# Will this change to a Trainium2 kernel pass its check?

The kernel runs 3 model parts in a row (pythia, phi, minicpm) on the 8 cores of one Trainium2 chip. It is written with Tile and Bass and kept as a source tree under src/, which a build step joins into one file. The check builds it, runs it in the instruction-level simulator with the race detector on, and compares the outputs with a reference. The source before the change passes.

## The change

~~~diff
--- a/src/minicpm/loads.py
+++ b/src/minicpm/loads.py
@@ -3,7 +3,7 @@
 from src.common.stream import Load
 from src.common.transpose import as_row, load_columns
 from src.common.weights import Sliced, model_slices
-from src.minicpm.config import B, C, KT_F, ROW_COS, ROW_GC, ROW_SIN, WD_CUTS, WD_EARLY, WQ_CUTS
+from src.minicpm.config import B, BL, C, KT_F, ROW_COS, ROW_GC, ROW_SIN, WD_CUTS, WD_EARLY, WQ_CUTS
 FLIGHT = 4
 def load_small(k):
     rows = k.rows
@@ -34,15 +34,16 @@
     w_kv = Load(k.wkv, (k.wkv[:], model_slices(k.ins["w_kv"], 0, 20)))
     k.stream.run("front", [w_q[0], w_uk, w_kv, *w_q[1:]])
 def load_cache(k):
-    loads = [_rot(k, 0), _latents(k, 0), _latents(k, 1), _rot(k, 1), _latents(k, 2), _latents(k, 3)]
-    k.stream.run("cache", loads)
+    k.lat = [*k.lat_first]
+    k.stream.run("cache", [_rot(k, 0), _latents(k, 0), _latents(k, 1), _rot(k, 1), _latents(k, 2)])
+def load_last(k):
+    k.lat.append(k.lat_last)
+    w_o = k.ins["w_o"].rearrange("(j q c) n -> q j (c n)", j=4, c=5)
+    loads = [Load(k.wo, (k.wo[:, j].rearrange("p c n -> p (c n)"), w_o[:, j])) for j in range(4)]
+    k.stream.run("latents3", [_latents(k, BL - 1), *loads])
 def load_absorbed(k, after):
     w_uv = k.ins["w_uv"].rearrange("(p k) h e -> p (k h e)", p=P)
     k.stream.run("absorbed", _cut(k.wuv, k.wuv[:].rearrange("p k h e -> p (k h e)"), w_uv, 5), after, FLIGHT)
-def load_w_o(k, after):
-    w_o = k.ins["w_o"].rearrange("(j q c) n -> q j (c n)", j=4, c=5)
-    loads = [Load(k.wo, (k.wo[:, j].rearrange("p c n -> p (c n)"), w_o[:, j])) for j in range(4)]
-    k.stream.run("w_o", loads, after)
 def _down(k, tiles, first):
     src = k.ins["w_down"][0 : KT_F * P, :].rearrange("(p t) n -> p t n", p=P)
     return [Load(tile_, (tile_[:], src[:, t : t + 1])) for t, tile_ in enumerate(tiles, first)]
--- a/src/minicpm/plan.py
+++ b/src/minicpm/plan.py
@@ -27,11 +27,12 @@
     live("phi.v", "query", wq=[[P, (b - a) * HL * HQ] for a, b in WQ_CUTS.cuts], wkv=[P, KD, KV])
     live("phi.v", "head", gain=[B, NL])
     live("phi.v", "head", wuk=[P, 2, HL * HE], rows=[1, ROW_END])
-    live("phi.down", "keys", rot=[[P, 32, ROT]] * 2)
+    live("phi.v", "keys", rot=[[P, 32, ROT]] * 2)
     live("phi.out", "mix", wuv=[P, 2, H, HE])
-    live("query", "mix", wo=[P, 4, 5, NL])
+    live("phi.down", "mix", wo=[P, 4, 5, NL])
     live("keys", "ffn", wg=WG_CUTS.tiles(FL, 2))
-    live("phi.down", "attention", lat=[[P, ST, C]] * BL)
+    live("phi.v", "attention", lat_first=[[P, ST, C]] * (BL - 1))
+    live("phi.down", "attention", lat_last=[P, ST, C])
     live("phi.down", "query", wukt=[HE, HL, 2, P], rope=[P, ROT], sel4=[P, BL])
     live("phi.down", "query", F32, cs=[P, 2], nsin=[P, 1], m7=[P, 2], eps_x=[P, 1])
     live("phi.down", "head", sq=[B, 2, B])
--- a/src/minicpm/queries.py
+++ b/src/minicpm/queries.py
@@ -28,7 +28,6 @@
     k.exchange.send("x", parts, tracked=True, repeat="R p f -> S (R p) f")
     k.exchange.arrive("x", k.recv_odd)
     copy(k, "v", k.xs[:], rows)
-    return k.exchange.cc.last_trigger
 def rms_of_x(k):
     acc = k.ps[AT.rms][:, 0:1]
     for g in range(4):
--- a/src/phi/plan.py
+++ b/src/phi/plan.py
@@ -19,7 +19,7 @@
     live("up", "qk", F32, copies=2, shifts=[P, GROUP, T])
     live("head", "up", s16=[[P, 2, NT]] * 2)
     live("head", "up", bup=[P, JT])
-    live("head", "v", wqk=WQKV_CUTS.tiles(NQ, 2))
+    live("head", "qk", wqk=WQKV_CUTS.tiles(NQ, 2))
     live("head", "v", wv=WQKV_CUTS.tiles(NQ), cos=[P, NT, ROT], sin=[P, NT, ROT])
     live("up", "v", hT=[P, KD, T])
     live("up", "minicpm.query", wdown_first=[[P, D]] * DOWN_EARLY)
--- a/src/phi/weave.py
+++ b/src/phi/weave.py
@@ -81,9 +81,9 @@
     prepare()
     fill = woven_chunks(k, 1)
     fill(9)
-    sent = hand_on(finish_first(k))
+    hand_on(finish_first(k))
     fill()
     fill = woven_chunks(k, 2)
     fill(8)
-    return sent, fill
+    return fill
 
--- a/src/schedule.py
+++ b/src/schedule.py
@@ -45,16 +45,16 @@
         phi_weave.qk(phi)
         stage("phi.v", minicpm_loads.load_small, minicpm)
         minicpm_loads.load_front(minicpm)
+        minicpm_loads.load_cache(minicpm)
+        phi.stream.flush(late=True)
         phi_weave.v(phi)
-        phi.stream.flush(late=True)
-        stage("phi.down", minicpm_loads.load_cache, minicpm)
+        stage("phi.down", minicpm_loads.load_last, minicpm)
         phi_weave.down(phi, lambda: minicpm_weave.begin(minicpm))
         stage("phi.out", minicpm_loads.load_absorbed, minicpm, phi.exchange.settle())
         prepare = lambda: minicpm_weave.prepare(minicpm)
         hand_on = lambda y: minicpm_queries.hand_on_x(minicpm, y[0:minicpm_config.B, :])
-        sent, fill = stage("minicpm.head", phi_weave.out, phi, prepare, hand_on)
-        stage("minicpm.query", minicpm_loads.load_w_o, minicpm, sent)
-        minicpm_weave.query(minicpm, fill, lambda: phi_down.last_chunks(phi))
+        fill = stage("minicpm.head", phi_weave.out, phi, prepare, hand_on)
+        stage("minicpm.query", minicpm_weave.query, minicpm, fill, lambda: phi_down.last_chunks(phi))
         phi_down.send_rest(phi)
         stage("minicpm.keys", minicpm_weave.keys, minicpm)
         stage("minicpm.attention", minicpm_weave.attention, minicpm)
~~~

## Review

The diff alone is known so far; it edits the live ranges of rot, lat, wo and wqk in two plan files. What does src/minicpm/plan.py declare for each tile?

~~~text
$ cat -n src/minicpm/plan.py | sed -n '1,80p'
1	from types import SimpleNamespace
2	from src.common.arena import Lives
3	from src.common.base import D, F32, KD, N_CORES, NL, P
4	from src.minicpm.config import (
5	    B, BL, C, FL, H, HE, HL, HQ, KT_F, KV, NB, REM, ROT, ROW, ROW_END, ST, WD_EARLY, WG_CUTS, WQ_CUTS, X_TILES,
6	)
7	AT = SimpleNamespace(
8	    rows=6, w_uk=(7, 5), turned_x=(3, 4), rms=5, queries=(2, 6), new=7, turned_queries=3, absorbed=(3, 4), rope=5,
9	    rot=((6, 7), (5, 5)), early_keys=(((2, 3), (4, 5)), ((0, 1), (2, 3))), new_rows=(6, 7),
10	    received=(4, 0, 1), scores=((0, 1, 2, 3), (4, 5, 6, 7)), late_keys=((4, 5), (6, 7)), new_columns=7, new_scores=7,
11	    weights=(((0, 1), (2, 3)), ((1, 3), (4, 5), (1, 3))), context=(0, 2), inverse=(2, 6),
12	    mixed=(0, 1, 2), turned_mix=(7, 0, 1, 3, 4), w_o=(2, 6), turned_x2=(3, 4),
13	    gate_up=5, squares=7, turned_hid=(0, 1, 3, 4), shares=(2, 7, 0), out=6,
14	)
15	IDLE = dict(
16	    latents=(0, 1), queries=(4, 2), received=(2, 1), keys_2a=(6, 1), keys_2b=(4, 1),
17	    keys_3a=(6, 1), tail=(3, 1), context=(2, 1), before_fetch=(5, 4), mix=(2, 8), w_o=(1, 1), x2=(0, 8),
18	    activation=(2, 4),
19	    hid=(2, 1), shares=(0, 6),
20	)
21	def plan():
22	    live = Lives("minicpm")
23	    live.banks(ps=(1, 5, 0, 4, 2, 3, 6, 7))
24	    live("phi.qk", "keys", kvrecv=[P, KV])
25	    live("phi.qk", "ffn", recv_even=[P, HL * ROW], recv_odd=[P, 2 * X_TILES * B])
26	    live("phi.out", "mix", xs=[B, NL])
27	    live("phi.v", "query", wq=[[P, (b - a) * HL * HQ] for a, b in WQ_CUTS.cuts], wkv=[P, KD, KV])
28	    live("phi.v", "head", gain=[B, NL])
29	    live("phi.v", "head", wuk=[P, 2, HL * HE], rows=[1, ROW_END])
30	    live("phi.down", "keys", rot=[[P, 32, ROT]] * 2)
31	    live("phi.out", "mix", wuv=[P, 2, H, HE])
32	    live("query", "mix", wo=[P, 4, 5, NL])
33	    live("keys", "ffn", wg=WG_CUTS.tiles(FL, 2))
34	    live("phi.down", "attention", lat=[[P, ST, C]] * BL)
35	    live("phi.down", "query", wukt=[HE, HL, 2, P], rope=[P, ROT], sel4=[P, BL])
36	    live("phi.down", "query", F32, cs=[P, 2], nsin=[P, 1], m7=[P, 2], eps_x=[P, 1])
37	    live("phi.down", "head", sq=[B, 2, B])
38	    live("phi.down", "ffn", s4=[P, B])
39	    live("phi.down", "keys", sel=[P, BL, 64])
40	    live("phi.down", "keys", F32, mask=[P, N_CORES], sm=[P, ROT], cm=[P, KV])
41	    live("phi.down", "attention", idp=[P, 2, H], gcb=[P, C], qe=[P, 2, BL, 64], qr=[P, BL, 64])
42	    live("head", "head", scaled=[B, NL], squares=[B, NL])
43	    live("head", "head", F32, ssum=[B, 1])
44	    live("head", "query", xturned=[B, 2, X_TILES, B])
45	    live("query", "query", qpart=[P, HL * HQ], qt=[HQ, HL * B])
46	    live("query", "query", F32, rx=[P, 1])
47	    live("query", "keys", qsend=[B, HL * ROW], kvsend=[P, KV])
48	    live("keys", "keys", F32, nrow=[P, KV], nturn=[P, ROT])
49	    live("keys", "keys", dexp=[P, N_CORES, KV], junk=[P, C])
50	    live("keys", "attention", F32, ssq=[P, 2], rst=[P, 2])
51	    live("keys", "attention", nlat=[P, 2, C + ROT])
52	    live("query", "attention", rott=[P, BL * 4, P])
53	    live("keys", "attention", copies=3, kt=[P, ST, P, 2])
54	    live("keys", "ffn", gmt=[P, 1, KD])
55	    live("attention", "attention", ncol=[P, 2, 6], pm=[P, 8, P, 2], ptw=[[P, 2, 8, H, 2]] * 2, dg=[[P, 2, H]] * 2)
56	    live("attention", "attention", F32, snew=[P, 2], mx=[[P, 4]] * 2, m4=[[P, 1]] * 2, nb=[[P, 1]] * 2)
57	    live("attention", "attention", F32, sums=[[P, 5]] * 2, total=[[P, 1]] * 2, rs=[[P, 1]] * 2, rsb=[[P, 2, H]] * 2)
58	    live("attention", "mix", ctxt=[P, 2, BL, H])
59	    live("mix", "mix", mixrow=[P, 640], mixt=[P, 5, 4, B], x2s=[B, KD, B])
60	    live("mix", "ffn", part=[P, NL])
61	    live("mix", "ffn", F32, gz=[P, 224])
62	    live("mix", "ffn", wdr=[REM, D], wd_late=[[P, 1, D]] * (KT_F - WD_EARLY))
63	    live("keys", "ffn", wd_early=[[P, 1, D]] * WD_EARLY)
64	    live("ffn", "ffn", h2t=[P, KD, B], sq2=[P, KD, B], psend=[P, N_CORES, NB], sqs=[P, B], hid=[P, 224])
65	    live("ffn", "ffn", hidt=[P, KT_F, B], hidr=[REM, B], fin=[P, NB])
66	    live("ffn", "ffn", F32, r2=[P, 1])
67	    return live
~~~

The lines so far, with Lives from src.common.arena, leave open how tiles are placed. What does src/common/arena.py do to place a tile?

~~~text
$ cat -n src/common/arena.py | sed -n '1,80p'
1	from bisect import insort
2	from math import prod
3	from random import Random
4	from src.common.base import BANK_BYTES, BF16, F32, PSUM
5	ALIGN = 32
6	SMALL = 640
7	MOVES, CLIMBS = 2000, 12
8	SIZE = {BF16: 2, F32: 4}
9	class Spec:
10	    def __init__(self, name, shape, dtype, born, dies, copies):
11	        self.name, self.shape, self.dtype = name.replace(".", "_"), shape, dtype
12	        self.born, self.dies, self.copies, self.taken = born, dies, copies, 0
13	        self.stride = -(-prod(shape[1:]) * SIZE[dtype] // ALIGN) * ALIGN
14	        self.bytes = self.family = self.stride * copies
15	class Family(list):
16	    def __init__(self, shapes, wrap=list):
17	        super().__init__(shapes)
18	        self.wrap = wrap
19	class Lives:
20	    def __init__(self, layer):
21	        self.layer, self.tiles, self.turns = layer, {}, {}
22	    def banks(self, **turns):
23	        self.turns |= {f"{self.layer}.{name}": list(turn) for name, turn in turns.items()}
24	    def __call__(self, born, dies, dtype=BF16, copies=1, **shapes):
25	        born, dies = (s if "." in s else f"{self.layer}.{s}" for s in (born, dies))
26	        for name, shape in shapes.items():
27	            name, alone = f"{self.layer}.{name}", not isinstance(shape[0], list)
28	            family = [shape] if alone else shape
29	            specs = [Spec(f"{name}_{i}", form, dtype, born, dies, copies) for i, form in enumerate(family)]
30	            for spec in specs:
31	                spec.family = sum(s.bytes for s in specs)
32	            self.tiles[name] = specs, (lambda tiles: tiles[0]) if alone else getattr(shape, "wrap", list)
33	class Block:
34	    def __init__(self, specs):
35	        self.specs, self.first, self.last = specs, specs[0].first, specs[0].last
36	        self.bytes = sum(s.bytes for s in specs)
37	    def place(self, at):
38	        for s in self.specs:
39	            s.at = at
40	            at += s.bytes
41	def pack(specs, stages, limit):
42	    when = {stage: n for n, stage in enumerate(stages)}
43	    small, blocks = {}, []
44	    for s in specs:
45	        s.first, s.last = when[s.born], when[s.dies]
46	        assert s.first <= s.last, s.name
47	        if s.bytes <= SMALL:
48	            small.setdefault((s.first, s.last), []).append(s)
49	        else:
50	            blocks.append(Block([s]))
51	    blocks += map(Block, small.values())
52	    life = lambda b: b.last - b.first + 1
53	    orders = (
54	        lambda b: -b.bytes, lambda b: -b.bytes * life(b), lambda b: (-life(b), -b.bytes), lambda b: (b.first, -b.bytes),
55	        lambda b: (-b.last, -b.bytes), lambda b: (b.first, b.last, -b.bytes),
56	    )
57	    def plan(queue):
58	        at = first_fit(queue)
59	        return sum(max(0, start + b.bytes - limit) for b, start in at.items()), at, queue
60	    def climb(best, dice):
61	        for _ in range(MOVES):
62	            over, at, order = best
63	            if not over:
64	                break
65	            queue = list(order)
66	            high = [n for n, b in enumerate(queue) if at[b] + b.bytes > limit]
67	            n = dice.choice(high) if dice.random() < 0.5 else dice.randrange(len(queue))
68	            block = queue.pop(n)
69	            queue.insert(dice.randrange(n) if n and dice.random() < 0.7 else dice.randrange(len(queue) + 1), block)
70	            new = plan(queue)
71	            if new[0] <= over:
72	                best = new
73	        return best
74	    foot = best = min((plan(sorted(blocks, key=key)) for key in orders), key=lambda p: p[0])
75	    for seed in range(CLIMBS):
76	        if best[0]:
77	            best = min(best, climb(foot, Random(seed)), key=lambda p: p[0])
78	    at = best[1]
79	    for block, start in at.items():
80	        block.place(start)
~~~

Lines 41 to 80 of src/common/arena.py showed a first-fit packer with up to twelve seeded climbs over stage lifetimes, but not its ending or enter. What happens when the packing stays over the limit, and what does enter do with tiles that end and tiles that begin?

~~~text
$ cat -n src/common/arena.py | sed -n '78,137p'
78	    at = best[1]
79	    for block, start in at.items():
80	        block.place(start)
81	    return max(start + block.bytes for block, start in at.items())
82	def first_fit(blocks):
83	    placed, at = [], {}
84	    for new in blocks:
85	        lowest = 0
86	        for start, end, s in placed:
87	            if s.first <= new.last and new.first <= s.last:
88	                if lowest + new.bytes <= start:
89	                    break
90	                lowest = max(lowest, end)
91	        at[new] = lowest
92	        insort(placed, (lowest, lowest + new.bytes, new), key=lambda p: p[0])
93	    return at
94	class Arena:
95	    def __init__(self, ctx, tc, stages, plans):
96	        self.stages, self.now, self.layers = stages, -1, {}
97	        self.tiles = {name: tiles for plan in plans for name, tiles in plan.tiles.items()}
98	        self.turns = {name: turn for plan in plans for name, turn in plan.turns.items()}
99	        limit = tc.nc.sbuf_bytes_remaining // ALIGN * ALIGN
100	        height = pack([s for specs, _ in self.tiles.values() for s in specs], stages, limit)
101	        assert height <= limit, f"the plan needs {height} of {limit} bytes"
102	        self.sbuf = ctx.enter_context(tc.tile_pool(name="sbuf", bufs=1))
103	        self.psum = ctx.enter_context(tc.tile_pool(name="psum", bufs=1, space=PSUM))
104	    def serve(self, layer, name):
105	        self.layers.setdefault(name, []).append(layer)
106	    def enter(self, stage):
107	        self.now += 1
108	        assert self.stages[self.now] == stage, f"{stage} where {self.stages[self.now]} is due"
109	        for name, (specs, wrap) in self.tiles.items():
110	            plan, attribute = name.split(".")
111	            if specs[0].copies > 1:
112	                continue
113	            if specs[0].last == self.now - 1:
114	                for layer in self.layers[plan]:
115	                    delattr(layer, attribute)
116	            if specs[0].first == self.now:
117	                tile = wrap([self.place(s) for s in specs])
118	                for layer in self.layers[plan]:
119	                    setattr(layer, attribute, tile)
120	    def close(self):
121	        assert self.now == len(self.stages) - 1, f"ends in {self.stages[self.now]}"
122	    def place(self, spec):
123	        assert spec.first <= self.now <= spec.last, f"{spec.name} in {self.stages[self.now]}"
124	        at = spec.at + spec.taken % spec.copies * spec.stride
125	        spec.taken += 1
126	        return self.sbuf.tile(spec.shape, spec.dtype, name=spec.name, offset=at)
127	    def fresh(self, name):
128	        return self.place(self.tiles[name][0][0])
129	    def by_claim(self, names, *later):
130	        ours, takers = ([s for name in group for s in self.tiles[name][0]] for group in (names, later))
131	        meets = lambda a, b: a.at < b.at + b.bytes and b.at < a.at + a.bytes
132	        first = [next((n for n, t in enumerate(takers) if meets(s, t)), len(takers)) for s in ours]
133	        return sorted(range(len(first)), key=first.__getitem__)
134	    def bank(self, name, shape, dtype):
135	        turn = self.turns[name]
136	        turn.append(turn.pop(0))
137	        return self.psum.tile(shape, dtype, name=f"{name.replace('.', '_')}_b{turn[-1]}", offset=turn[-1] * BANK_BYTES)
~~~

The lines so far do not show the stream behind run and flush; the diff names src.common.stream. On which engine queues do loads, pieces and flushes issue, and how do they wait on the tiles?

~~~text
$ cat -n src/common/stream.py | sed -n '1,49p'
1	from src.common.order import hold
2	RING = 8
3	class Load:
4	    def __init__(self, tiles, *pieces, row=None):
5	        self.tiles, self.pieces, self.row = tiles if isinstance(tiles, list) else [tiles], pieces, row
6	class Stream:
7	    def __init__(self, tc):
8	        self.tc, self.nc, self.turn, self.stores, self.late = tc, tc.nc, 0, [], []
9	        self.sems = [tc.alloc_semaphore(f"bulk{n}") for n in range(RING)]
10	        self.row_sems = [tc.alloc_semaphore(f"rows{n}") for n in range(2)]
11	        self.ranks = {}
12	    def run(self, name, loads, after=None, flight=RING):
13	        sp, done, counts = self.nc.sync, {}, [0] * RING
14	        begun = self.turn
15	        with self.tc.tile_critical(name=name, done=done):
16	            if after is not None:
17	                hold(self.tc, self.tc.active_crit_inst, after, "stream gate")
18	            for load in loads:
19	                n, before = self.turn % RING, (self.turn - flight) % RING
20	                if self.turn - flight >= begun:
21	                    sp.wait_ge(self.sems[before], counts[before])
22	                for out, in_ in load.pieces:
23	                    sp.dma_start(out=out, in_=in_, max_dma_last_dim=load.row).then_inc(self.sems[n], 16)
24	                counts[n] += 16 * len(load.pieces)
25	                done.setdefault((self.sems[n], counts[n]), []).extend(load.tiles)
26	                self.turn += 1
27	        self.flush()
28	    def flush(self, late=False, after=None):
29	        for out, in_ in [*self.stores, *(self.late if late else [])]:
30	            store = self.store_now(self.nc.sync, out, in_)
31	            if after is not None:
32	                hold(self.tc, store.ins, after, "store gate")
33	        self.stores, self.late = [], [] if late else self.late
34	    def piece(self, out, in_, engine=None):
35	        return (engine or self.nc.sync).dma_start(out=out, in_=in_)
36	    def rows(self, name, tiles, pieces):
37	        sem = self.row_sems[0]
38	        self.row_sems.reverse()
39	        with self.tc.tile_critical(name=name, done={(sem, 16 * len(pieces)): tiles}):
40	            for out, in_ in pieces:
41	                self.nc.scalar.dma_start(out=out, in_=in_).then_inc(sem, 16)
42	    def rank(self, engine):
43	        if id(engine) not in self.ranks:
44	            self.ranks[id(engine)] = engine.partition_id()
45	        return self.ranks[id(engine)]
46	    def store(self, out, in_, late=False):
47	        (self.late if late else self.stores).append((out, in_))
48	    def store_now(self, engine, out, in_):
49	        return engine.dma_start(out=out, in_=in_, cond=self.rank(engine) == 0)
~~~

The diff places load_cache before phi_weave.v while wqk now ends at qk. Where does src/phi/weave.py read wqk, in qk or also in v?

~~~text
$ cat -n src/phi/weave.py | sed -n '1,80p'
1	from src.common.base import CHUNKS, P
2	from src.common.heads import JT, NQ, REST, mix_transpose, sum_biases
3	from src.common.partials import chunk_banks
4	from src.common.transpose import copy
5	from src.phi.attention import mix_values, scores, transpose_p, transpose_qk
6	from src.phi.config import NT
7	from src.phi.down import down_first, down_last, down_rest, finish_first, residual, woven_chunks
8	from src.phi.loads import load_down, load_qkv, load_wo
9	from src.phi.norm import finish_stats, gains_as_tokens, normalize, spread_stats
10	from src.phi.qkv import angles, finish_qk, finish_v, project_qk, project_v
11	from src.phi.up import finish_up, open_up, project_up, save_up
12	def head(k, after):
13	    k.qk_acc, k.v_acc, k.s = ([None] * NT for _ in range(3))
14	    load_qkv(k, after)
15	    gains_as_tokens(k)
16	    finish_stats(k)
17	def up(k, beside):
18	    load_down(k)
19	    open_up(k)
20	    project_up(k, 0, 3)
21	    sum_biases(k)
22	    copy(k, "g", k.bupf[:], k.bup[:])
23	    angles(k)
24	    spread_stats(k)
25	    project_up(k, 3, 18)
26	    for g in range(5):
27	        normalize(k, g)
28	    beside()
29	    project_up(k, 18, 20, by_feature=True)
30	    save_up(k)
31	def qk(k):
32	    k.pool.memset(k.wo[2][REST:, :], 0.0)
33	    load_wo(k)
34	    project_qk(k, 0, 0, 1, 2, 3)
35	    project_qk(k, 1, 0)
36	    project_qk(k, 0, 4)
37	    finish_up(k, 0, 5)
38	    finish_qk(k, 0)
39	    finish_up(k, 5, 7)
40	    project_qk(k, 1, 1, 2)
41	    transpose_qk(k, 0)
42	    project_qk(k, 1, 3)
43	    scores(k, 0)
44	    project_qk(k, 1, 4)
45	def v(k):
46	    k.pool.memset(k.mix[:, :, NQ:], 0.0)
47	    k.pool.memset(k.mixR[REST:, :], 0.0)
48	    k.rest_of = lambda tt: k.mixR[:, tt * P : (tt + 1) * P]
49	    finish_qk(k, 1)
50	    project_v(k, 0, 0, 18)
51	    transpose_qk(k, 1)
52	    project_v(k, 0, 18, 20)
53	    project_v(k, 1, 0, 4)
54	    scores(k, 1)
55	    finish_v(k, 0)
56	    project_v(k, 1, 4, 20)
57	    finish_v(k, 1)
58	def down(k, beside):
59	    k.acc0, k.part = chunk_banks(k, CHUNKS), [k.part_first]
60	    transpose_p(k, 0)
61	    down_first(k, 0, 1, range(3))
62	    transpose_p(k, 1)
63	    down_first(k, 1, 2, range(3))
64	    mix_values(k, 0)
65	    down_first(k, 2, 3, range(3))
66	    mix_values(k, 1)
67	    mix_transpose(k, 0)
68	    finish_up(k, 7, 8)
69	    down_first(k, 3, 4, range(3))
70	    mix_transpose(k, 1)
71	    finish_up(k, 8, 10)
72	    residual(k)
73	    beside()
74	    down_first(k, 4, 6, range(3))
75	    down_first(k, 0, 6, range(3, 5))
76	    down_first(k, 6, JT - 2)
77	    down_last(k, JT - 2)
78	def out(k, prepare, hand_on):
79	    k.part.append(k.part_last)
80	    down_rest(k, 0)
~~~

Lines 34 to 44 of src/phi/weave.py call project_qk, imported from src.phi.qkv, inside qk. Which function of src/phi/qkv.py reads wqk, and can the reading be deferred into the v stage through a generator?

~~~text
$ cat -n src/phi/qkv.py | sed -n '1,31p'
1	from src.common.base import KD, P
2	from src.common.heads import HL, NQ, add_biases, double_angles, rotate
3	from src.common.matmul import accumulate
4	from src.common.transpose import copy
5	from src.phi.config import ROT, WQKV_CUTS
6	def project_qk(k, tt, *chunks):
7	    if 0 in chunks:
8	        k.qk_acc[tt] = k.bank("qk", [P, 2, 512])
9	    for t in (t for c in chunks for t in range(*WQKV_CUTS.cuts[c])):
10	        for i in range(2):
11	            k.pe.matmul(
12	                k.qk_acc[tt][:, i, :NQ], k.hT[:, t, tt * P : (tt + 1) * P], k.wqk[t][:, i, :],
13	                start=t == 0, stop=t == KD - 1,
14	            )
15	def project_v(k, tt, t0, t1):
16	    if t0 == 0:
17	        k.v_acc[tt] = k.bank("v", [P, NQ])
18	    pairs = ((k.hT[:, t, tt * P : (tt + 1) * P], k.wv[t]) for t in range(t0, t1))
19	    accumulate(k, k.v_acc[tt][:], pairs, first=t0 == 0, last=t1 == KD)
20	def finish_v(k, tt):
21	    add_biases(k, (k.v[:, tt, :], k.v_acc[tt][:], k.bqkv[:, 2, :]))
22	def angles(k):
23	    double_angles(k, k.cos2, k.sin2, k.cos[:], k.sin[:])
24	def finish_qk(k, tt):
25	    add_biases(k, (k.full[:], k.qk_acc[tt][:, :, :NQ], k.bqkv[:, 0:2, :]))
26	    src = k.full[:].rearrange("p i (h e) -> p i h e", h=HL)
27	    out = k.qk[:, tt, :, :].rearrange("p (i h) e -> p i h e", i=2)
28	    wide = lambda t: t[:, tt, :].unsqueeze(1).unsqueeze(1).to_broadcast([P, 2, HL, 2 * ROT])
29	    turns = slice(0, 2 * ROT)
30	    rotate(k.dve, out[:, :, :, turns], src[:, :, :, turns], wide(k.cos2), wide(k.sin2), k.rot_a[:], k.rot_b[:])
31	    copy(k, "a", out[:, :, :, 2 * ROT :], src[:, :, :, 2 * ROT :])
~~~

The diff shows one declaration of src/phi/plan.py changed, wqk from v to qk. Which Phi tiles live through qk, v and down, so that the byte sums at each stage can be compared?

~~~text
$ cat -n src/phi/plan.py | sed -n '1,50p'
1	from src.common.arena import Lives
2	from src.common.base import D, F32, KD, N_CORES, NL, P
3	from src.common.heads import E, FL, HL, JT, NQ
4	from src.common.norms import STATS
5	from src.phi.config import DOWN_EARLY, GROUP, ROT, T, NT, WQKV_CUTS, WUP_CUTS
6	def plan():
7	    live = Lives("phi")
8	    live.banks(spread=[3], up=[6, 7, 1, 5, 0, 4])
9	    live.banks(qk=[2, 6], v=[5, 0], turned_heads=[1, 4], scores=[2, 4, 6, 7], probs=[2, 6], values=[7, 2], mix=[6, 7])
10	    live.banks(chunk=[3, 1, 4, 5, 0, 6, 7, 6, 7, 6])
11	    live("pythia.down", "head", columns=[P, 2, KD])
12	    live("pythia.down", "up", wup=WUP_CUTS.tiles(FL), bout=[P, 2, NL])
13	    live("pythia.down", "v", bqkv=[P, 3, NL])
14	    live("pythia.down", "qk", xg=[[P, KD, P + 2], [P, KD, P]])
15	    live("pythia.down", "up", F32, gbf=[P, KD, 2])
16	    live("pythia.down", "up", F32, stats=[P, N_CORES * NT * STATS])
17	    live("head", "up", F32, mv=[P, NT, 2], s32=[P, 2, NT])
18	    live("up", "qk", F32, scaled=[P, GROUP, T])
19	    live("up", "qk", F32, copies=2, shifts=[P, GROUP, T])
20	    live("head", "up", s16=[[P, 2, NT]] * 2)
21	    live("head", "up", bup=[P, JT])
22	    live("head", "v", wqk=WQKV_CUTS.tiles(NQ, 2))
23	    live("head", "v", wv=WQKV_CUTS.tiles(NQ), cos=[P, NT, ROT], sin=[P, NT, ROT])
24	    live("up", "v", hT=[P, KD, T])
25	    live("up", "minicpm.query", wdown_first=[[P, D]] * DOWN_EARLY)
26	    live("qk", "minicpm.query", wdown_last=[[P, D]] * (JT - DOWN_EARLY))
27	    live("up", "down", F32, spread=[P, 2, T], saved=[P, JT, NT, P + 2], up_bias=[P, JT], bupf=[P, JT], bsum=[P, NL])
28	    live("up", "v", F32, cos2=[P, NT, 2 * ROT], sin2=[P, NT, 2 * ROT])
29	    live("qk", "v", F32, neg=[P, NT, HL])
30	    live("qk", "v", F32, full=[P, 2, NQ], rot_a=[P, 2, HL, 2 * ROT], rot_b=[P, 2, HL, 2 * ROT])
31	    live("qk", "v", qk=[P, NT, 2 * HL, E], qkT=[E, 2 * HL, T])
32	    live("qk", "down", p=[[P, HL, (tt + 1) * P] for tt in range(NT)])
33	    live("qk", "down", F32, sums=[P, NT, HL])
34	    live("v", "down", mix=[P, NT, 3 * P])
35	    live("qk", "minicpm.query", hid=[P, JT, T], mixR=[P, T])
36	    live("qk", "minicpm.head", recv_first=[P, N_CORES, NL])
37	    live("qk", "minicpm.mix", recv_last=[P, N_CORES, NL])
38	    live("v", "down", v=[P, NT, NQ])
39	    live("qk", "minicpm.query", wo=[[P, D]] * 3)
40	    live("down", "down", pT=[[P, HL, tt + 1, P] for tt in range(NT)])
41	    live("down", "down", F32, rinv=[P, NT, HL])
42	    live("down", "minicpm.query", mixT=[P, 2, T])
43	    live("down", "out", part_first=[P, N_CORES, NL])
44	    live("out", "minicpm.mix", part_last=[P, N_CORES, NL])
45	    live("down", "minicpm.head", F32, rest_first=[P, NL])
46	    live("down", "minicpm.mix", F32, rest_last=[P, NL])
47	    live("out", "minicpm.head", four=[P, 4, NL])
48	    live("out", "minicpm.ffn", y=[[P, NL]] * NT)
49	    live("out", "minicpm.head", F32, two=[P, 2, NL], one=[P, NL])
50	    return live
~~~

Lines 34 to 44 of src/phi/weave.py end every wqk read inside qk. Open hazards: ring counts reset per run, tile overlap, packer height. The declared spans are read but their waits are not. Which pages and lines of docs/ describe critical sections and offset tiles?

~~~text
$ grep -rnE 'critical|offset=' docs
(library or docs, not printed)
~~~

docs/trainium-docs/programming-models/02-tile.md has a section on offset tiles, from line 46 on. Which waits does Tile add when a new tile is placed over an earlier one?

~~~text
$ cat -n docs/trainium-docs/programming-models/02-tile.md | sed -n '46,92p'
(library or docs, not printed)
~~~

02-tile.md says that where a tile is placed by offset= (which auto_bufs ignores) over bytes of earlier-written tiles, Tile holds its first write until those tiles have been used for the last time. Lines 99 to 101 of src/common/arena.py refuse a packing above the remaining SBUF bytes. That hazard needs sizes. Which values do ST, C, BL, ROT, KV, HQ, HE and the cuts have in src/minicpm/config.py?

~~~text
$ cat -n src/minicpm/config.py | sed -n '1,40p'
1	from src.common.base import ALL_CORES
2	from src.common.weights import Cuts
3	B = 32
4	BL = 4
5	HL = 5
6	H = 40
7	HQ = 96
8	HE = 64
9	ROT = 32
10	C = 256
11	ROW = C + ROT
12	KV = 36
13	ST = 16
14	FL = 800
15	KT_F = 6
16	REM = 32
17	NB = 80
18	X_TILES = 11
19	EPS = 1e-6
20	SCALE = 0.102062073
21	WQ_CUTS = Cuts(((0, 14), (14, 20)))
22	WG_CUTS = Cuts(((0, 5), (5, 10), (10, 15), (15, 20)))
23	WD_CUTS = Cuts((t, t + 1) for t in range(6))
24	WD_EARLY = 1
25	ROW_GC = 0
26	ROW_COS = ROW_GC + C
27	ROW_SIN = ROW_COS + 32
28	ROW_END = ROW_SIN + 32
29	def input_shard_spec():
30	    return {
31	        "w_q": (None, ALL_CORES),
32	        "w_kv": (None, ALL_CORES),
33	        "lat_past": (ALL_CORES, None, None),
34	        "rot_past": (ALL_CORES, None, None),
35	        "w_uk": (None, ALL_CORES, None),
36	        "w_o": (None, ALL_CORES),
37	        "w_gate": (None, ALL_CORES),
38	        "w_up": (None, ALL_CORES),
39	        "w_down": (ALL_CORES, None),
40	    }
~~~

NL, D, T, JT, E and the cuts of the other parts are still unknown. Which values do these constants have in src/?

~~~text
$ grep -rnE '^(P|D|KD|NL|N_CORES|H|HL|E|FL|JT|NQ|REST|T|NT|ROT|GROUP|STATS|DOWN_EARLY|DOWN_FREED|BANK_BYTES|CHUNKS|GROUPS|WUP_CUTS|WQKV_CUTS|HL, |P, |D, |T, |E, |.*=.*Sliced|.*=.*Cuts).*=|layer\(|Layer\(|serve\(|self\.stream' src
src/main.py:18:        run(program.arena, *(Layer(program, name, ins, out) for (name, _, _), out in zip(LAYERS, outs)))
src/pythia/config.py:4:T = 512
src/pythia/config.py:5:NT = T // P
src/pythia/config.py:6:ROT = 10
src/pythia/config.py:8:STATS_EDGES = {0: (512, 1024, 1408, 1792, 2176, 2560)}
src/pythia/config.py:10:WQKV_CUTS = Cuts(((0, 2), (2, 4), (4, 6), (6, 8), (8, 12), (12, 16), (16, 18), (18, 20)))
src/pythia/config.py:11:DOWN_FREED = 8
src/pythia/config.py:12:WUP_CUTS = Cuts((t, t + 2) for t in range(0, 20, 2))
src/pythia/head.py:12:PAIR = (0, 1)
src/common/handover.py:4:GROUPS_T = 4
src/common/handover.py:5:GROUP_T = KD // GROUPS_T
src/common/base.py:7:ENG = mybir.EngineType
src/common/base.py:8:PSUM = bass.MemoryType.PSUM
src/common/base.py:9:P = 128
src/common/base.py:10:D = 2560
src/common/base.py:11:KD = D // P
src/common/base.py:12:N_CORES = 8
src/common/base.py:13:NL = D // N_CORES
src/common/base.py:15:CHUNKS = NL // CW
src/common/base.py:16:BANK_BYTES = 2048
src/common/base.py:18:GROUPS = [list(range(N_CORES))]
src/common/layer.py:12:        self.stream = Stream(tc)
src/common/layer.py:16:        self.stream.flush(late=True)
src/common/layer.py:23:        self.arena.serve(self, name)
src/common/layer.py:24:        self.arena.serve(self, "all")
src/common/arena.py:104:    def serve(self, layer, name):
src/common/heads.py:8:HL = 4
src/common/heads.py:9:E = 80
src/common/heads.py:10:NQ = HL * E
src/common/heads.py:11:REST = NQ - 2 * P
src/common/heads.py:12:FL = 10240 // N_CORES
src/common/heads.py:13:JT = FL // P
src/common/heads.py:16:EPS = 1e-5
src/common/norms.py:3:STATS = 6
src/phi/config.py:4:T = 256
src/phi/config.py:5:NT = T // P
src/phi/config.py:6:ROT = 16
src/phi/config.py:7:GROUP = 4
src/phi/config.py:8:DOWN_EARLY = 8
src/phi/config.py:9:WUP_CUTS = Cuts((*((t, t + 1) for t in range(4)), *((t, t + 2) for t in range(4, KD, 2))))
(52 lines in all)
~~~

The sizes read give 25600 bytes per partition for wqk. The limit is open. Which numbers do the docs give for usable SBUF bytes per partition?

~~~text
$ grep -rnE '[0-9]+ ?(KiB|KB|bytes)( are)? (usable|per partition|of SBUF|/ ?partition)|sbuf_bytes_remaining|sbuf_usable|usable.*(partition|SBUF)' docs
(library or docs, not printed)
~~~

docs/trainium-docs/memories/01-sbuf.md line 22 puts usable SBUF near 208 KiB per partition. Packer fragmentation stays open. Does the check accept the changed kernel?

## Verdict

1. The change moves rot and three latents to phi.v, flushes late stores before phi_weave.v, loads w_o behind the fourth latent in phi.down without its gate, and ends wqk at qk.
2. Reuse of wqk bytes: src/phi/weave.py lines 34 to 44 issue both token tiles' project_qk in qk; v calls none. By the rule of 02-tile.md stated above for tiles placed by offset=, an early load that lands on bytes of wqk waits for those reads.
3. Ring: the two new runs hold five loads each, below RING 8, so no flight wait. All four w_o pieces list wo.
4. Attribute lat holds four tiles before phi_weave.down. The new waits that were traced point backward, so a cycle is unlikely.
5. Memory weighs most. phi.v loses 25600 bytes and gains 4096 + 24576, net 3072. phi.down and phi.out each gain 20 * 320 * 2 = 12800. The declared tiles add to about 200 thousand bytes per partition, against about 208 KiB usable. Fragmentation in first_fit was not computed and stays open; the seeded climbs likely find a fit.
6. Also open: src/common/order.py was not read. The outcome is likely a pass.

Forecast: passes.

## The check

~~~text
tile_stack_pythia_phi_minicpm_b.py: 50 modules, 2480 lines
Relative error of output 0 in the simulator: 3.986e-03
Relative error of output 1 in the simulator: 5.793e-03
Relative error of output 2 in the simulator: 7.385e-03
1 passed
~~~

## What the pass rests on

The check passed, so the packer found a place for every tile. In phi.v, the early end of wqk frees 25600 bytes for rot, 4096, and three latents, 24576. Does the build still place all tiles when wqk alone keeps its former life through phi.v?

The change rests on wqk ending at phi.qk. It holds 20 * 2 * 320 * 2 = 25600 bytes per partition, and rot with lat_first now needs 2 * 32 * 32 * 2 + 3 * 16 * 256 * 2 = 28672 in phi.v. With wqk alive through phi.v, both must lie side by side; the tiles declared there then likely add to more than 220 thousand bytes, above the roughly 208 KiB usable. No order of first_fit can help, so the assertion at line 101 of src/common/arena.py should stop the build.

~~~diff
--- a/src/phi/plan.py
+++ b/src/phi/plan.py
@@ -19,7 +19,7 @@
     live("up", "qk", F32, copies=2, shifts=[P, GROUP, T])
     live("head", "up", s16=[[P, 2, NT]] * 2)
     live("head", "up", bup=[P, JT])
-    live("head", "qk", wqk=WQKV_CUTS.tiles(NQ, 2))
+    live("head", "v", wqk=WQKV_CUTS.tiles(NQ, 2))
     live("head", "v", wv=WQKV_CUTS.tiles(NQ), cos=[P, NT, ROT], sin=[P, NT, ROT])
     live("up", "v", hT=[P, KD, T])
     live("up", "minicpm.query", wdown_first=[[P, D]] * DOWN_EARLY)
~~~

Out of memory: the build should stop in Arena with the assertion that the plan needs more bytes than the limit, likely by over ten thousand bytes, before any core runs.

~~~text
tile_stack_pythia_phi_minicpm_b.py: 50 modules, 2480 lines
src/main.py:16: in tile_stack_pythia_phi_minicpm_b_kernel
src/common/layer.py:11: in __init__
src/common/arena.py:101: in __init__
E   AssertionError: the plan needs 225344 of 212832 bytes
1 failed
~~~

## Why

In src/phi/plan.py the change ends wqk at qk; src/phi/weave.py calls project_qk, which reads wqk, in qk and not in v. In phi.v this takes 25600 bytes per partition out of the plan, while rot adds 4096 and lat_first 24576. With wqk's life put back to v and nothing else altered, the assertion at line 101 of src/common/arena.py stopped the build: the plan needed 225344 of 212832 bytes. That run isolates the room for the tiles, not the waits on reused bytes, the earlier flush of late stores or the w_o load without its gate. In these runs, wqk kept through phi.v failed together with rot and three latents born there; the plan held where wqk ended at qk or where those tiles began in phi.down.

Read before the verdict: src/minicpm/plan.py:1-80, src/common/arena.py:1-80, src/common/arena.py:78-137, src/common/stream.py:1-49, src/phi/weave.py:1-80, src/phi/qkv.py:1-31, src/phi/plan.py:1-50, docs/trainium-docs/programming-models/02-tile.md:46-92, src/minicpm/config.py:1-40.
